# Will this change to a Trainium2 kernel pass its check?

The kernel runs 3 model parts in a row (sdxl, openelm, qwen317) on the 8 cores of one Trainium2 chip. It is written with Tile and Bass and kept as a source tree under src/, which a build step joins into one file. The check builds it, runs it in the instruction-level simulator with the race detector on, and compares the outputs with a reference. The source before the change passes.

## The change

~~~diff
--- a/src/common/mlp.py
+++ b/src/common/mlp.py
@@ -16,10 +16,10 @@
         else:
             nc.vector.scalar_tensor_tensor(out=hid[:rows, mt, :], in0=up[:rows, :], scalar=bias[:rows, 1, mt : mt + 1], in1=a[:rows, :], op0=ALU.add, op1=ALU.mult)
         yield
-def down(k, banks, outs, lhs, w, mts, cols, engines="av"):
+def down(k, banks, outs, lhs, rhs, mts, cols, engines="av"):
     for c, out in enumerate(outs):
         ps = k.bank(banks, [P, cols])
-        chain(k.nc, ps[:], ((lhs(mt, rows), w[:rows, mt, c * cols : (c + 1) * cols]) for mt, rows in enumerate(mts)))
+        chain(k.nc, ps[:], ((lhs(mt, rows), rhs(c, mt, rows)) for mt, rows in enumerate(mts)))
         k.copy(engines[c % len(engines)], out, ps[:])
         yield
 def run(work):
--- a/src/common/rows.py
+++ b/src/common/rows.py
@@ -2,21 +2,20 @@
 def project(k, ps, steps, lhs, w, width, first=True):
     half = width // 2
     for i, n in enumerate(steps):
-        left, right = lhs(n), w(n)
+        left, right = lhs(n), [w(n, j) for j in range(2)]
         for c in range(2):
             for j in range(2):
-                out, rhs = ps[64 * j : 64 * j + 64, c, :], right[:, j * width + c * half : j * width + (c + 1) * half]
+                out, rhs = ps[64 * j : 64 * j + 64, c, :], right[j][:, c * half : (c + 1) * half]
                 k.nc.tensor.matmul(out, left, rhs, start=first and i == 0, stop=i == len(steps) - 1)
 def seed(k, ps, rows):
     n = ps.shape[-1]
     for c in range(2):
         k.nc.tensor.matmul(ps[:, c, :], k.ident32[:], rows[:, c * n : (c + 1) * n], start=True, stop=False)
-def transposed(k, out, rows, blocks, stride):
+def transposed(k, out, rows, blocks):
     nc, ps = k.nc, k.bank("tr", [P, blocks, P], BF16)
     cut = (blocks + 1) // 2
     for m in range(blocks):
-        src = rows[:, m : m + blocks * (P - 1) + 1 : blocks] if stride else rows[:, m * P : (m + 1) * P]
-        nc.tensor.transpose(ps[:, m, :], src, k.ident[:])
+        nc.tensor.transpose(ps[:, m, :], rows[:, m * P : (m + 1) * P], k.ident[:])
         if m == cut - 1:
             nc.vector.tensor_copy(out[:, 0:cut, :], ps[:, 0:cut, :])
     nc.scalar.copy(out[:, cut:blocks, :], ps[:, cut:blocks, :])
--- a/src/common/stream.py
+++ b/src/common/stream.py
@@ -1,6 +1,6 @@
 from src.common.order import after
 class Stream:
-    def __init__(self, k, loads, depth=6):
+    def __init__(self, k, loads, depth=4):
         self.k, self.todo, self.count, self.gates = k, list(loads), 0, []
         self.sems = [k.tc.alloc_semaphore(f"stream{n}") for n in range(depth)]
     def gate(self, inst):
--- a/src/openelm/attn.py
+++ b/src/openelm/attn.py
@@ -30,7 +30,7 @@
     nc.vector.tensor_mul(mix[:], outs[:, :, 0:64], small[:, 4:7].unsqueeze(2).to_broadcast([P, 3, 64]))
     k.filler.take(1)
 def project(k):
-    nc, mix, mT, wA, wB = k.nc, k.tile("o_mix"), k.tile("o_mixT"), k.tile("o_woA"), k.tile("o_woB")
+    nc, mix, mT = k.nc, k.tile("o_mix"), k.tile("o_mixT")
     out = k.bank("wide", [P, cfg.PIECE])
     rows(k, out, False)
     ps = k.bank("tr", [P, 2, P], BF16)
@@ -39,14 +39,15 @@
     nc.vector.tensor_copy(mT[:, 0, :], ps[:, 0, :])
     nc.scalar.copy(mT[:64, 1, :], ps[:64, 1, :])
     for n in range(8):
-        h, count, w = n % 4, (128, 64)[n // 4], (wA, wB)[n // 4]
+        h, count = n % 4, (128, 64)[n // 4]
         for j in range(4):
-            lhs, rhs = mT[:count, n // 4, 32 * h : 32 * h + 32], w[:count, h, cfg.PIECE * j : cfg.PIECE * (j + 1)]
+            w = k.tile(f"o_wo{'AB'[n // 4]}{j // 2}")
+            lhs, rhs = mT[:count, n // 4, 32 * h : 32 * h + 32], w[:count, h, cfg.PIECE * (j % 2) : cfg.PIECE * (j % 2 + 1)]
             nc.tensor.matmul(out[32 * j : 32 * j + 32, :], lhs, rhs, start=False, stop=n == 7)
     h2, hT = k.tile("o_h2"), k.tile("o_h2T")
     rms_split(k, h2[:], out[:], k.tile("o_row_g_m")[:], cfg.EPS, cfg.WIDTH, [(k.sums[32], slice(0, cfg.PIECE))], "o_rms2")
     k.filler.take(2)
-    transposed(k, hT, h2, 3, stride=True)
+    transposed(k, hT, h2, 3)
     k.exchange.gather("o_h2T_all", hT[:].rearrange("p m c -> p (m c)"), "R p c -> S p R c")
     nc.scalar.copy(k.tile("o_x1")[:], out[:])
 
--- a/src/openelm/ffn.py
+++ b/src/openelm/ffn.py
@@ -3,13 +3,13 @@
 from src.common.linear import chain
 from src.openelm import config as cfg
 def work(k, half, banks):
-    hT, w = k.tile("o_h2T_all"), (k.tile("o_wgate"), k.tile("o_wup"))
-    hid, part, wd = k.tile(f"o_hid{half}"), k.tile(f"o_part{half}"), k.tile("o_wdown")
+    hT, hid, part = k.tile("o_h2T_all"), k.tile(f"o_hid{half}"), k.tile(f"o_part{half}")
     rhs = lambda n: hT[:, :, 32 * n + 16 * half : 32 * n + 16 * half + 16]
-    weight = lambda i, n, cols: w[i][:, n % 4, n // 4, cols]
+    weight = lambda i, n, cols: k.tile(f"o_w{('gate', 'up')[i]}{n % 4 // 2}")[:, n % 2, n // 4, cols]
+    down = lambda c, mt, rows: k.tile(f"o_wdown{c // 2}")[:rows, mt, cfg.PIECE * (c % 2) : cfg.PIECE * (c % 2 + 1)]
     acts = [k.tile(f"o_act{n}") for n in range(2)]
     yield from mlp.hidden(k, banks, hid, P, cfg.KT, rhs, weight, cfg.MTS, ACT.Silu, acts)
-    yield from mlp.down(k, banks, [part[:, j, :] for j in range(4)], lambda mt, rows: hid[:rows, mt, :], wd, cfg.MTS, cfg.PIECE)
+    yield from mlp.down(k, banks, [part[:, j, :] for j in range(4)], lambda mt, rows: hid[:rows, mt, :], down, cfg.MTS, cfg.PIECE)
     k.exchange.scatter(f"o_part_all{half}", part[:], "R (S q) j c -> S (j q) R c", dst=k.tile(f"o_part_all{half}")[0:64, :, :])
 def total(k, out, halves, group):
     ps = k.bank(group, [P, cfg.PIECE])
--- a/src/openelm/inputs.py
+++ b/src/openelm/inputs.py
@@ -20,5 +20,5 @@
     h = k.tile("o_h1")
     rms_split(k, h[:], ps[:], k.tile("o_row_g_a")[:], cfg.EPS, cfg.WIDTH, [(k.sums[32], slice(0, cfg.PIECE))], "o_rms1")
     k.filler.take(1)
-    transposed(k, k.tile("o_h1T"), h, 3, stride=True)
+    transposed(k, k.tile("o_h1T"), h, 3)
 
--- a/src/openelm/load.py
+++ b/src/openelm/load.py
@@ -2,19 +2,20 @@
 from concourse import bass
 from src.common.core import ALU, P
 from src.openelm import config as cfg
-from src.sdxl.load import blocked
+from src.sdxl.load import blocked, tiled
 def token_tables():
     c, row, key = np.arange(8)[:, None], np.arange(P)[None, :] % 32, np.arange(256)
     own = 128 * (row // 16) + 16 * c + row % 16
     keys = 128 * (key // 16 % 2) + 16 * (key // 32) + key % 16
     return own.astype(np.float32), keys.astype(np.float32)[None, :]
-def mask(k):
+def mask_inputs(k):
     nc = k.nc
     own, keys = token_tables()
     own, keys = nc.inline_tensor(own, name="o_own_tokens"), nc.inline_tensor(keys, name="o_key_tokens")
-    qtok, ktok, out = k.tile("o_qtok"), k.tile("o_ktok"), k.tile("o_mask")
-    nc.sync.dma_start(out=qtok[:], in_=own[bass.ds(k.pid, 1), :].rearrange("a p -> p a"))
-    nc.sync.dma_start(out=ktok[:], in_=keys[0, :].partition_broadcast(P))
+    nc.sync.dma_start(out=k.tile("o_qtok")[:], in_=own[bass.ds(k.pid, 1), :].rearrange("a p -> p a"))
+    nc.sync.dma_start(out=k.tile("o_ktok")[:], in_=keys[0, :].partition_broadcast(P))
+def mask(k):
+    nc, qtok, ktok, out = k.nc, k.tile("o_qtok"), k.tile("o_ktok"), k.tile("o_mask")
     nc.vector.tensor_scalar(out=out[:], in0=ktok[:], scalar1=qtok[:], scalar2=cfg.MASKED, op0=ALU.is_gt, op1=ALU.mult)
 def rope_inputs(k):
     nc, ins, raw, g = k.nc, k.ins, k.tile("o_cs_in"), k.tile("o_g_in")
@@ -56,12 +57,14 @@
     for j in range(4):
         rows = slice(j * cfg.PIECE, (j + 1) * cfg.PIECE)
         for name in ("q", "gate", "up"):
-            out.setdefault(f"o_w{name}", []).append((lambda t, j=j: t[:, j, :, :], blocked(w(name)[rows, :], 3)))
+            out.setdefault(f"o_w{name}{j // 2}", []).append((lambda t, j=j: t[:, j % 2, :, :], tiled(w(name)[rows, :])))
         for n, name in enumerate(("k", "v")):
-            out.setdefault("o_wkv", []).append((lambda t, j=j, n=n: t[:, n, j, :, :], blocked(w(name)[rows, :], 3)))
+            out.setdefault("o_wkv", []).append((lambda t, j=j, n=n: t[:, n, j, :, :], tiled(w(name)[rows, :])))
     by_head = lambda lo: w("o")[lo : lo + 256, :].rearrange("(h e) n -> e h n", e=64)
-    out["o_woA"] = [(lambda t, half=half: t[64 * half : 64 * half + 64, :, :], by_head(256 * half)) for half in range(2)]
-    out["o_woB"] = [(lambda t: t[0:64, :, :], by_head(512))]
-    out["o_wdown"] = [(lambda t: t[:, 0:3, :], w("down")[0:384, :].rearrange("(k p) n -> p k n", p=P)), (lambda t: t[0:64, 3, :], w("down")[384:448, :])]
+    for c in range(2):
+        cols = slice(c * 768, (c + 1) * 768)
+        out[f"o_woA{c}"] = [(lambda t, half=half: t[64 * half : 64 * half + 64, :, :], by_head(256 * half)[:, :, cols]) for half in range(2)]
+        out[f"o_woB{c}"] = [(lambda t: t[0:64, :, :], by_head(512)[:, :, cols])]
+        out[f"o_wdown{c}"] = [(lambda t: t[:, 0:3, :], tiled(w("down")[0:384, cols])), (lambda t: t[0:64, 3, :], w("down")[384:448, cols])]
     return out
 
--- a/src/openelm/plan.py
+++ b/src/openelm/plan.py
@@ -13,13 +13,11 @@
     region("o_halves", [2, 128], BF16, "start", "q_ffn"),
 ]
 WEIGHTS = [
-    region("o_wq", [4, 3, 768], BF16, "s_cq", "o_qkv"),
+    *[region(f"o_wq{n}", [2, 3, 768], BF16, "s_cq", "o_qkv") for n in range(2)],
     region("o_wkv", [2, 4, 3, 192], BF16, "s_cattn", "o_qkv"),
-    region("o_woA", [4, 1536], BF16, "s_co", "o_wo"),
-    region("o_woB", [4, 1536], BF16, "s_co", "o_wo"),
-    region("o_wgate", [4, 3, 448], BF16, "s_ln3", "q_ffn"),
-    region("o_wup", [4, 3, 448], BF16, "s_ln3", "q_ffn"),
-    region("o_wdown", [4, 1536], BF16, "o_kv", "q_ffn"),
+    *[region(f"o_wo{n}{c}", [4, 768], BF16, "s_co", "o_wo") for n in "AB" for c in range(2)],
+    *[region(f"o_w{n}{c}", [2, 3, 448], BF16, "s_ln3", "q_ffn") for n in ("gate", "up") for c in range(2)],
+    *[region(f"o_wdown{c}", [4, 768], BF16, "o_kv", "q_ffn") for c in range(2)],
 ]
 WORK = [
     *[region(f"o_rms{n}_small", [8], F32, s, s) for n, s in ((1, "o_in"), (2, "o_wo"))],
--- a/src/openelm/qkv.py
+++ b/src/openelm/qkv.py
@@ -1,13 +1,13 @@
 from src.common.core import ACT, ALU, BF16, P, X
 from src.openelm import config as cfg
 def run(k):
-    nc, hT, wq, wkv = k.nc, k.tile("o_h1T"), k.tile("o_wq"), k.tile("o_wkv")
+    nc, hT, wkv = k.nc, k.tile("o_h1T"), k.tile("o_wkv")
     ps = k.bank("wide", [P, 320])
     for n in range(cfg.KT):
         (m, j), lhs = divmod(n, 4), hT[:, n // 4, n % 4 * 32 : n % 4 * 32 + 32]
         last = n == cfg.KT - 1
         for u in range(4):
-            nc.tensor.matmul(ps[32 * u : 32 * u + 32, 0:192], lhs, wq[:, j, m, 192 * u : 192 * u + 192], start=n == 0, stop=False)
+            nc.tensor.matmul(ps[32 * u : 32 * u + 32, 0:192], lhs, k.tile(f"o_wq{j // 2}")[:, j % 2, m, 192 * u : 192 * u + 192], start=n == 0, stop=False)
         for u in range(4):
             v = min(u, 2)
             nc.tensor.matmul(ps[32 * u : 32 * u + 32, 192:320], lhs, wkv[:, :, j, m, 64 * v : 64 * v + 64], start=False, stop=last)
--- a/src/qwen317/ffn.py
+++ b/src/qwen317/ffn.py
@@ -12,8 +12,7 @@
     mlp.run(mlp.hidden(k, "mm", hid, P, cfg.KT, rhs, lambda i, n, cols: weight(k, i, n, cols), cfg.MTS, ACT.Silu, acts))
     ps = [k.bank("mm", [P, 512]) for _ in range(4)]
     for c in range(4):
-        cols = slice(c * 512, (c + 1) * 512)
-        chain(k.nc, ps[c][:], ((hid[:, mt, :], k.tile(f"q_wdown{mt // 3}")[:, mt % 3, cols]) for mt in range(6)))
+        chain(k.nc, ps[c][:], ((hid[:, mt, :], k.tile(f"q_wdown{c}")[:, mt, :]) for mt in range(6)))
         k.copy("av"[c % 2], part[:, c, :], ps[c][:])
     src = part[:].rearrange("p c n -> p (c n)").rearrange("p (j n) -> p j n", n=cfg.PIECE)
     k.exchange.scatter("q_part_all", src, "R (S q) j c -> S (j q) R c")
--- a/src/qwen317/inputs.py
+++ b/src/qwen317/inputs.py
@@ -18,12 +18,12 @@
     k.filler.take(3)
     hT, ps = k.tile("q_hT"), k.bank("tr", [P, 3, P], BF16)
     for m in range(3):
-        nc.tensor.transpose(ps[:, m, :], h[:, 0, m : m + 3 * (P - 1) + 1 : 3], k.ident[:])
+        nc.tensor.transpose(ps[:, m, :], h[:, 0, m * P : (m + 1) * P], k.ident[:])
     view = ps[:].rearrange("p m (j c) -> p m j c", j=4)
     nc.vector.tensor_copy(hT[:, 0:12, :].rearrange("p (m j) q -> p m j q", m=3), view[:, :, :, 0:16])
     ps = k.bank("tr", [P, 4, 64], BF16)
     for m in range(3):
-        nc.tensor.transpose(ps[:, m, :], h[0:64, 1, m : m + 3 * (P - 1) + 1 : 3], k.ident[0:64, 0:64])
+        nc.tensor.transpose(ps[:, m, :], h[0:64, 1, m * P : (m + 1) * P], k.ident[0:64, 0:64])
     nc.tensor.transpose(ps[:, 3, :], h[0:64, 1, 0:128], k.ident[0:64, 0:64])
     nc.scalar.copy(hT[:, 12:15, :], ps[:, 0:3, 0:16])
     nc.scalar.copy(hT[:, 15, :], ps[:, 3, 32:48])
--- a/src/qwen317/load.py
+++ b/src/qwen317/load.py
@@ -1,7 +1,7 @@
 import numpy as np
 from src.common.core import P
 from src.qwen317 import config as cfg
-from src.sdxl.load import blocked
+from src.sdxl.load import tiled
 def vectors(k):
     nc, g, row = k.nc, k.ins["qwen317_g_m"], k.tile("q_row")
     nc.gpsimd.memset(row[:, 1, :], 0.0)
@@ -19,9 +19,9 @@
     w, whole, out = (lambda name: k.ins[f"qwen317_w_{name}"]), (lambda t: t[:]), {}
     for name in ("gate", "up"):
         for j in range(5):
-            out[f"q_w{name}{j}"] = [(whole, blocked(w(name)[384 * j : 384 * (j + 1), :], 3))]
+            out[f"q_w{name}{j}"] = [(whole, tiled(w(name)[384 * j : 384 * (j + 1), :]))]
         out[f"q_w{name}5"] = [(lambda t: t[:, 0, :], w(name)[1920:2048, :])]
-    for c in range(2):
-        out[f"q_wdown{c}"] = [(whole, w("down")[384 * c : 384 * (c + 1), :].rearrange("(k p) n -> p k n", p=P))]
+    for c in range(4):
+        out[f"q_wdown{c}"] = [(whole, tiled(w("down")[:, 512 * c : 512 * (c + 1)]))]
     return out
 
--- a/src/qwen317/plan.py
+++ b/src/qwen317/plan.py
@@ -4,7 +4,7 @@
     region("q_weigh", [2, 128], F32, "start", "q_in"),
     region("q_row", [2, 384], BF16, "start", "q_in"),
     *[region(f"q_w{n}{j}", [3 if j < 5 else 1, 768], BF16, "o_attn" if n == "gate" else "o_ffn0", "q_ffn") for n in ("gate", "up") for j in range(6)],
-    *[region(f"q_wdown{c}", [3, 2048], BF16, "o_ffn0", "q_ffn") for c in range(2)],
+    *[region(f"q_wdown{c}", [6, 512], BF16, "o_ffn0", "q_ffn") for c in range(4)],
     region("q_rms_small", [8], F32, "q_in", "q_in"),
     region("q_rms_sq", [384], BF16, "q_in", "q_in"),
     region("q_h", [2, 384], BF16, "q_in", "q_in"),
--- a/src/schedule.py
+++ b/src/schedule.py
@@ -19,10 +19,11 @@
 from src.sdxl import ckv, crossattn, ffn, ln1, load, oproj, qkv, selfattn
 from src.sdxl.plan import REGIONS
 LOADS = [
-    "s_wk", "s_wv", "s_wq", "s_mem", "s_wckv", "s_wo0", "s_wo1", "s_wo2", "s_wo3", "s_wcq0", "s_wcq1", "s_wco0", "s_wco1",
-    "s_wgate0", "s_wgate1", "s_wup0", "s_wup1", "s_wdown",
-    "o_wq", "o_wkv", "o_woA", "o_woB", "o_wgate", "o_wup", "o_wdown",
-    *[f"q_w{n}{j}" for n in ("gate", "up") for j in range(6)], "q_wdown0", "q_wdown1",
+    "s_wk", "s_wv", "s_wq", "s_mem", "s_wckv", *[f"s_wo{g}" for g in range(4)],
+    *[f"s_w{n}{j}{c}" for n in ("cq", "co") for j in range(2) for c in range(2)],
+    *[f"s_w{n}{j}" for n in ("gate", "up", "down") for j in range(2)],
+    "o_wq0", "o_wq1", "o_wkv", "o_woA0", "o_woA1", "o_woB0", "o_woB1", *[f"o_w{n}{c}" for n in ("gate", "up", "down") for c in range(2)],
+    *[f"q_w{n}{j}" for n in ("gate", "up") for j in range(6)], *[f"q_wdown{c}" for c in range(4)],
 ]
 def at(k, stage):
     k.arena.now = AT[stage]
@@ -40,8 +41,9 @@
     k.stream.pump(until="s_wckv")
     load.own_rows(k)
     load.rows(k, ["b_o", "g_c", "b_c", "b_co"])
+    o_load.mask_inputs(k)
+    o_load.rope_inputs(k)
     at(k, "s_ln1")
-    o_load.rope_inputs(k)
     load.rows(k, ["g_m", "b_m", "b_down"])
     o_load.vectors(k)
     q_load.vectors(k)
--- a/src/sdxl/ckv.py
+++ b/src/sdxl/ckv.py
@@ -13,14 +13,16 @@
     chain(nc, ps[:], ((memT[:, kt, :], w[:, :, kt, :]) for kt in range(cfg.SRC_KT)))
     own = k.tile("s_ckv")
     nc.vector.tensor_copy(own[:], ps[:])
-    k.exchange.gather("s_ckv_all", own[:], "R p t c -> S p t (R c)")
+    k.exchange.gather("s_ckv_all", own[:].rearrange("p t c -> p (t c)"), "R p c -> S p R c", dst=k.tile("s_ckv_all")[:].rearrange("p r t c -> p r (t c)"))
 def turn(k):
-    nc, every, kcT, V = k.nc, k.tile("s_ckv_all"), k.tile("s_kcT"), k.tile("s_Vc")
+    nc, every, kcT, V, keys, values = k.nc, *(k.tile(f"s_{n}") for n in ("ckv_all", "kcT", "Vc", "ck", "cv"))
     nc.gpsimd.memset(V[:, :, 64:65], 1.0)
+    for t, (engine, out) in enumerate(((nc.scalar.copy, keys), (nc.gpsimd.tensor_copy, values))):
+        engine(out[:].rearrange("p (r c) -> p r c", r=8), every[:, :, t, :])
     for n, (lo, hi) in enumerate(((0, 5), (5, 10))):
         ps = k.bank("tr", [P, 5, P], BF16)
         for t in range(lo, hi):
-            nc.tensor.transpose(ps[:, t - lo, :], every[:, 0, t * P : (t + 1) * P], k.ident[:])
+            nc.tensor.transpose(ps[:, t - lo, :], keys[:, t * P : (t + 1) * P], k.ident[:])
         nc.scalar.copy(kcT[:, lo:hi, :], ps[:])
-    nc.gpsimd.tensor_copy(V[:, :, 0:64], every[:, 1, :].rearrange("p (h e) -> p h e", e=64))
+    nc.gpsimd.tensor_copy(V[:, :, 0:64], values[:].rearrange("p (h e) -> p h e", e=64))
 
--- a/src/sdxl/crossattn.py
+++ b/src/sdxl/crossattn.py
@@ -5,10 +5,10 @@
 def queries(k):
     nc, h2T, qc, ps = k.nc, k.tile("s_h2T"), k.tile("s_qc"), rows_bank(k)
     steps = [(j, m) for j in range(2) for m in range(5)]
-    project(k, ps, steps, lambda n: h2T[:, n[1], 64 * n[0] : 64 * n[0] + 64], lambda n: k.tile(f"s_wcq{n[0]}")[:, n[1], :], cfg.SPLIT)
+    project(k, ps, steps, lambda n: h2T[:, n[1], 64 * n[0] : 64 * n[0] + 64], lambda n, j: k.tile(f"s_wcq{n[0]}{j}")[:, n[1], :], cfg.SPLIT)
     nc.scalar.activation(qc[:, 0:320], ps[:, 0, :], ACT.Copy, scale=cfg.SCALE)
     nc.vector.tensor_scalar_mul(qc[:, 320:640], ps[:, 1, :], cfg.SCALE)
-    transposed(k, k.tile("s_qcT"), qc, 5, stride=False)
+    transposed(k, k.tile("s_qcT"), qc, 5)
 def scores(k, s):
     nc, qcT, kcT, pc, cmax = k.nc, k.tile("s_qcT"), k.tile("s_kcT"), k.tile("s_Pc"), k.tile("s_cmax")
     view = k.bank("row", [P, 2, 512])[:].rearrange("p a (m q) -> p (a m) q", q=P)
@@ -44,6 +44,6 @@
     mix(k, 1)
     x2 = rows_bank(k)
     seed(k, x2, k.tile("s_x1b"))
-    transposed(k, k.tile("s_mixcT"), k.tile("s_mixc"), 5, stride=True)
+    transposed(k, k.tile("s_mixcT"), k.tile("s_mixc"), 5)
     return x2
 
--- a/src/sdxl/ffn.py
+++ b/src/sdxl/ffn.py
@@ -8,7 +8,7 @@
     layer_norm_pair(k, h3[:], x2, k.tile("s_row_g_m")[:], k.tile("s_row_b_m")[:], cfg.EPS, "s_ln3")
     ps = k.bank("tr", [P, 5, P], BF16)
     for m in range(5):
-        nc.tensor.transpose(ps[:, m, :], h3[:, m : m + 5 * (P - 1) + 1 : 5], k.ident[:])
+        nc.tensor.transpose(ps[:, m, :], h3[:, m * P : (m + 1) * P], k.ident[:])
     for par in (1, 0):
         own = k.tile(f"s_h3T{par}")
         src = ps[:].rearrange("p m (j h r q) -> p (m j) h r q", j=2, h=2, r=2)[:, :, :, par, :]
@@ -23,10 +23,11 @@
     acts = [k.tile(f"s_act{n}") for n in range(2)]
     yield from mlp.hidden(k, banks, hid, 256, cfg.KT, rhs, weight, [P] * cfg.HT, ACT.Gelu_apprx_tanh, acts, bias)
 def down(k, par, banks):
-    hid, part, w = k.tile(f"s_hid{par}"), k.tile(f"s_part{par}"), k.tile("s_wdown")
+    hid, part = k.tile(f"s_hid{par}"), k.tile(f"s_part{par}")
     for half in range(2):
-        outs = [part[:, j, half, :] for j in range(4)]
-        yield from mlp.down(k, banks, outs, lambda mt, rows: hid[:, mt, half * P : (half + 1) * P], w, [P] * cfg.HT, cfg.QUARTER)
+        lhs = lambda mt, rows: hid[:, mt, half * P : (half + 1) * P]
+        rhs = lambda c, mt, rows: k.tile(f"s_wdown{c // 2}")[:, mt, c % 2 * 320 : c % 2 * 320 + 320]
+        yield from mlp.down(k, banks, [part[:, j, half, :] for j in range(4)], lhs, rhs, [P] * cfg.HT, cfg.QUARTER)
     k.exchange.scatter(f"s_part_all{par}", part[:].rearrange("p j h c -> p (j h) c"), "R (S q) a c -> S (a q) R c")
 def begin(k, par, group):
     ps, x2b = k.bank(group, [P, cfg.QUARTER]), k.tile("s_x2b")
--- a/src/sdxl/load.py
+++ b/src/sdxl/load.py
@@ -30,6 +30,11 @@
             k.nc.sync.dma_start(out=row[64 * j : 64 * j + 64, :], in_=src.partition_broadcast(64))
 def blocked(ap, m):
     return ap.rearrange("(p m) n -> p m n", m=m)
+def tiled(ap):
+    return ap.rearrange("(m p) n -> p m n", p=P)
+def cut(part, ap, pieces):
+    n = ap.shape[-1] // pieces
+    return [(lambda t, c=c: part(t)[:, c], ap[..., c * n : (c + 1) * n]) for c in range(pieces)]
 def weights(k):
     w = lambda name: k.ins[f"sdxl_w_{name}"]
     whole = lambda t: t[:]
@@ -38,10 +43,15 @@
     out["s_wckv"] = [(lambda t, n=n: t[:, n, :, :], blocked(w(name), 16)) for n, name in enumerate(("ck", "cv"))]
     for g in range(4):
         src = w("o")[g * 320 : (g + 1) * 320, :]
-        out[f"s_wo{g}"] = [(lambda t: t[:, 0:2, :], blocked(src[0:256, :], 2)), (lambda t: t[0:64, 2, :], src[256:320, :])]
+        out[f"s_wo{g}"] = cut(lambda t: t[:, :, 0:2, :], tiled(src[0:256, :]), 2) + cut(lambda t: t[0:64, :, 2, :], src[256:320, :], 2)
     for j in range(2):
-        for name in ("cq", "co", "gate", "up"):
-            out[f"s_w{name}{j}"] = [(whole, blocked(w(name)[j * cfg.SPLIT : (j + 1) * cfg.SPLIT, :], 5))]
-    out["s_wdown"] = [(whole, w("down").rearrange("(k p) n -> p k n", p=P))]
+        rows = slice(j * cfg.SPLIT, (j + 1) * cfg.SPLIT)
+        for name in ("cq", "co"):
+            for c, (part, src) in enumerate(cut(whole, tiled(w(name)[rows, :]), 2)):
+                out[f"s_w{name}{j}{c}"] = [(whole, src)]
+        for name in ("gate", "up"):
+            out[f"s_w{name}{j}"] = [(whole, tiled(w(name)[rows, :]))]
+    for c in range(2):
+        out[f"s_wdown{c}"] = [(whole, tiled(w("down")[:, c * cfg.SPLIT : (c + 1) * cfg.SPLIT]))]
     return out
 
--- a/src/sdxl/oproj.py
+++ b/src/sdxl/oproj.py
@@ -16,20 +16,20 @@
     for kt in range(3):
         rows = 128 if kt < 2 else 64
         for r in range(8):
-            src = got[0:32, r, kt : kt + 255 : 2] if kt < 2 else got[0:32, r, 256:320]
+            src = got[0:32, r, kt * P : kt * P + rows]
             nc.tensor.transpose(ps[:rows, kt, 32 * r : 32 * r + 32], src, k.ident[0:32, 0:32])
         k.copy("vav"[kt], mix[:rows, kt, :], ps[:rows, kt, :])
     rows = lambda n: 128 if n[0] < 2 else 64
     lhs = lambda n: mix[: rows(n), n[0], 64 * n[1] : 64 * n[1] + 64]
-    weight = lambda n: k.tile(f"s_wo{n[1]}")[: rows(n), n[0], :]
+    weight = lambda n, j: k.tile(f"s_wo{n[1]}")[: rows(n), j, n[0], :]
     project(k, x1, [(kt, g) for kt in range(3) for g in range(4)], lhs, weight, cfg.SPLIT, first=False)
     h2 = k.tile("s_h2")
     layer_norm_pair(k, h2[:], x1, k.tile("s_row_g_c")[:], k.tile("s_row_b_c")[:], cfg.EPS, "s_ln2", meanwhile=lambda: ckv.turn(k))
-    transposed(k, k.tile("s_h2T"), h2, 5, stride=True)
+    transposed(k, k.tile("s_h2T"), h2, 5)
     view = lambda ap: ap.rearrange("p (c n) -> p c n", c=2)
     nc.vector.tensor_add(view(k.tile("s_x1b")[:]), x1, view(k.tile("s_row_b_co")[:]))
 def cross_out(k, x2):
     mT = k.tile("s_mixcT")
     steps = [(j, m) for j in range(2) for m in range(5)]
-    project(k, x2, steps, lambda n: mT[:, n[1], 64 * n[0] : 64 * n[0] + 64], lambda n: k.tile(f"s_wco{n[0]}")[:, n[1], :], cfg.SPLIT, first=False)
+    project(k, x2, steps, lambda n: mT[:, n[1], 64 * n[0] : 64 * n[0] + 64], lambda n, j: k.tile(f"s_wco{n[0]}{j}")[:, n[1], :], cfg.SPLIT, first=False)
 
--- a/src/sdxl/plan.py
+++ b/src/sdxl/plan.py
@@ -24,11 +24,11 @@
     *[region(f"s_w{n}", [10, 320], BF16, "start", "s_qkv") for n in "qkv"],
     region("s_mem", [2048], BF16, "start", "s_ckv"),
     region("s_wckv", [2, 16, 160], BF16, "start", "s_ckv"),
-    *[region(f"s_wo{g}", [3, 1280], BF16, "start", "s_oproj") for g in range(4)],
-    *[region(f"s_wcq{j}", [5, 1280], BF16, "s_qkv", "s_cq") for j in range(2)],
-    *[region(f"s_wco{j}", [5, 1280], BF16, "s_attn", "s_co") for j in range(2)],
+    *[region(f"s_wo{g}", [2, 3, 640], BF16, "start", "s_oproj") for g in range(4)],
+    *[region(f"s_wcq{j}{c}", [5, 640], BF16, "s_qkv", "s_cq") for j in range(2) for c in range(2)],
+    *[region(f"s_wco{j}{c}", [5, 640], BF16, "s_attn", "s_co") for j in range(2) for c in range(2)],
     *[region(f"s_w{n}{j}", [5, 640], BF16, "s_attn", "o_wo") for n in ("gate", "up") for j in range(2)],
-    region("s_wdown", [5, 1280], BF16, "s_cq", "o_wo"),
+    *[region(f"s_wdown{c}", [5, 640], BF16, "s_cq", "o_wo") for c in range(2)],
 ]
 WORK = [
     *[region(f"s_xt{t}", [1280], BF16, "start", "s_ln1") for t in range(2)],
@@ -47,7 +47,8 @@
     region("s_mixO", [3, 256], BF16, "s_oproj", "s_oproj"),
     region("s_memT", [16, 128], BF16, "s_ckv", "s_ckv"),
     region("s_ckv", [2, 160], BF16, "s_ckv", "s_ckv"),
-    region("s_ckv_all", [2, 1280], BF16, "start", "s_cattn"),
+    region("s_ckv_all", [8, 2, 160], BF16, "start", "s_cattn"),
+    *[region(f"s_c{n}", [1280], BF16, "s_oproj", "s_oproj") for n in "kv"],
     region("s_kcT", [10, 128], BF16, "s_oproj", "s_cattn"),
     region("s_Vc", [20, 65], BF16, "s_oproj", "s_cattn"),
     region("s_xb", [640], F32, "s_ckv", "s_oproj"),
~~~

## Review

The diff lowers the default depth of Stream in src/common/stream.py from 6 to 4 and splits many weight tiles into more loads. How does Stream use its semaphores per load, what does a load wait for before it is issued, and what do gates order?

~~~text
$ cat -n src/common/stream.py | sed -n '1,60p'
1	from src.common.order import after
2	class Stream:
3	    def __init__(self, k, loads, depth=6):
4	        self.k, self.todo, self.count, self.gates = k, list(loads), 0, []
5	        self.sems = [k.tc.alloc_semaphore(f"stream{n}") for n in range(depth)]
6	    def gate(self, inst):
7	        self.gates = [inst]
8	    def start(self):
9	        k, (name, parts) = self.k, self.todo.pop(0)
10	        tile, sem = k.tile(name), self.sems[self.count % len(self.sems)]
11	        self.count += 1
12	        with k.tc.tile_critical(name=f"load_{name}", done={(sem, 16 * len(parts)): [tile]}) as section:
13	            for part, src in parts:
14	                k.nc.sync.dma_start(out=part(tile), in_=src).then_inc(sem, 16)
15	        for inst in self.gates:
16	            after(k.tc, section, inst, "the stream pauses for an exchange")
17	    def pump(self, until=None):
18	        k = self.k
19	        while self.todo and k.arena.regions[self.todo[0][0]].first <= k.arena.now:
20	            name = self.todo[0][0]
21	            self.start()
22	            if name == until:
23	                break
~~~

Each load takes one of depth semaphores in turn, adds 16 per part, and declares done at 16 times the parts. The schedule hunk calls mask_inputs and moves rope_inputs before the s_ln1 stage. In which order does src/schedule.py pump the loads, set stages and call the moved functions?

~~~text
$ cat -n src/schedule.py | sed -n '1,80p'
1	from src.common import consts
2	from src.common.arena import Arena
3	from src.common.core import Core
4	from src.common.exchange import Exchange
5	from src.common.mlp import run
6	from src.common.order import Filler
7	from src.common.stages import AT
8	from src.common.stream import Stream
9	from src.openelm import attn as o_attn
10	from src.openelm import ffn as o_ffn
11	from src.openelm import inputs as o_inputs
12	from src.openelm import load as o_load
13	from src.openelm import plan as o_plan
14	from src.openelm import qkv as o_qkv
15	from src.qwen317 import ffn as q_ffn
16	from src.qwen317 import inputs as q_inputs
17	from src.qwen317 import load as q_load
18	from src.qwen317 import plan as q_plan
19	from src.sdxl import ckv, crossattn, ffn, ln1, load, oproj, qkv, selfattn
20	from src.sdxl.plan import REGIONS
21	LOADS = [
22	    "s_wk", "s_wv", "s_wq", "s_mem", "s_wckv", "s_wo0", "s_wo1", "s_wo2", "s_wo3", "s_wcq0", "s_wcq1", "s_wco0", "s_wco1",
23	    "s_wgate0", "s_wgate1", "s_wup0", "s_wup1", "s_wdown",
24	    "o_wq", "o_wkv", "o_woA", "o_woB", "o_wgate", "o_wup", "o_wdown",
25	    *[f"q_w{n}{j}" for n in ("gate", "up") for j in range(6)], "q_wdown0", "q_wdown1",
26	]
27	def at(k, stage):
28	    k.arena.now = AT[stage]
29	    k.stream.pump()
30	def sdxl(k):
31	    k.arena.set_banks(tr=(0, 1), mm=(2, 3, 4, 5), acc=(6, 7), stat=(7,), row=(2, 4), warm=(6,))
32	    load.columns(k)
33	    consts.early(k)
34	    qkv.prepare(k)
35	    k.exchange.open(["s_kv_peer", "s_mix_all", "s_ckv_all"])
36	    k.stream.start()
37	    k.pid = k.nc.sync.partition_id()
38	    load.x_tiles(k)
39	    consts.late(k)
40	    k.stream.pump(until="s_wckv")
41	    load.own_rows(k)
42	    load.rows(k, ["b_o", "g_c", "b_c", "b_co"])
43	    at(k, "s_ln1")
44	    o_load.rope_inputs(k)
45	    load.rows(k, ["g_m", "b_m", "b_down"])
46	    o_load.vectors(k)
47	    q_load.vectors(k)
48	    ln1.run(k)
49	    at(k, "s_qkv")
50	    qkv.run(k)
51	    at(k, "s_attn")
52	    selfattn.attend(k)
53	    at(k, "s_ckv")
54	    ckv.project(k)
55	    x1 = oproj.begin(k)
56	    o_load.rope(k)
57	    o_load.mask(k)
58	    at(k, "s_oproj")
59	    oproj.self_out(k, x1)
60	    k.exchange.open(["s_h3T_all1", "s_h3T_all0", "s_part_all1"])
61	    at(k, "s_cq")
62	    crossattn.queries(k)
63	    at(k, "s_cattn")
64	    x2 = crossattn.attend(k)
65	    at(k, "s_co")
66	    oproj.cross_out(k, x2)
67	    at(k, "s_ln3")
68	    ffn.norm_and_gather(k, x2)
69	    at(k, "s_ffn1")
70	    k.arena.set_banks(tr=(0, 1), mm=(4, 5, 2, 3), wide=(6,), stat=(7,))
71	    y1 = ffn.begin(k, 1, "wide")
72	    run(ffn.hidden(k, 1, "mm"))
73	    run(ffn.down(k, 1, "mm"))
74	    at(k, "s_red1")
75	    k.arena.set_banks(tr=(0, 1), mm=(2, 3, 6), bg=(4, 5), wide=(6, 3), acc=(7,), stat=(7,))
76	    k.filler.add(ffn.background(k, 0, "bg"))
77	    k.filler.take(4)
78	    ffn.reduce(k, 1, y1)
79	def openelm(k):
80	    k.exchange.open(["o_kvT_all", "s_part_all0", "s_y_all1", "o_h2T_all", "o_part_all0", "q_hT_all"])
~~~

The schedule shows the change calling mask_inputs and rope_inputs while the stage is still start; whether their tiles exist then is not shown. The hazards so far are reuse of four stream semaphores, tile lifetimes, placement of resized regions, and the s_ckv_all gather. How does the Arena of line 2 place regions, check stages and order successive owners of bytes?

~~~text
$ cat -n src/common/arena.py | sed -n '1,75p'
1	from concourse import mybir
2	SBUF_BYTES = 188 * 1024
3	BANKS = 8
4	BANK_BYTES = 2048
5	SIZES = {mybir.dt.float32: 4, mybir.dt.bfloat16: 2}
6	class Region:
7	    def __init__(self, name, shape, dtype, first, last, offset=None):
8	        self.name, self.shape, self.dtype, self.first, self.last, self.offset = name, shape, dtype, first, last, offset
9	        size = SIZES[dtype]
10	        for n in shape[1:]:
11	            size *= n
12	        self.bytes = -(-size // 32) * 32
13	    def meets(self, other):
14	        return self.first <= other.last and other.first <= self.last
15	def pack(regions, capacity=SBUF_BYTES):
16	    placed = [r for r in regions if r.offset is not None]
17	    for r in sorted(regions, key=lambda r: (r.first - r.last - 1) * r.bytes):
18	        if r.offset is not None:
19	            continue
20	        busy = sorted((o.offset, o.offset + o.bytes) for o in placed if o.meets(r))
21	        at = 0
22	        for lo, hi in busy:
23	            if at + r.bytes <= lo:
24	                break
25	            at = max(at, hi)
26	        assert at + r.bytes <= capacity, f"no room for {r.name} ({r.bytes} bytes, stages {r.first} to {r.last}) at {at}"
27	        r.offset = at
28	        placed.append(r)
29	    return {r.name: r for r in regions}
30	class Arena:
31	    def __init__(self, sbuf, psum, regions):
32	        self.sbuf, self.psum, self.regions, self.now, self.serial = sbuf, psum, pack(regions), 0, 0
33	        self.banks, self.turn = {}, {}
34	    def tile(self, name):
35	        r = self.regions[name]
36	        assert r.first <= self.now <= r.last, f"{name} is planned for stages {r.first} to {r.last}, not {self.now}"
37	        return self.sbuf.tile(list(r.shape), r.dtype, name=name, offset=r.offset)
38	    def set_banks(self, **groups):
39	        self.banks, self.turn = groups, dict.fromkeys(groups, 0)
40	    def bank(self, group, shape, dtype=mybir.dt.float32):
41	        choice = self.banks[group]
42	        first = choice[self.turn[group] % len(choice)]
43	        self.turn[group] += 1
44	        self.serial += 1
45	        return self.psum.tile(list(shape), dtype, name=f"{group}_{self.serial}", offset=first * BANK_BYTES)
~~~

Lines 15 to 29 place larger lifetime-times-bytes regions first, at the lowest gap, and assert against 188 * 1024 bytes; tile asserts that the stage lies within the lifetime. Successive owners are ordered elsewhere. The diff resizes regions in src/sdxl/plan.py and adds s_ck and s_cv: which bytes, lifetimes and stages does that plan give?

~~~text
$ cat -n src/sdxl/plan.py | sed -n '1,80p'
1	from src.common.arena import Region
2	from src.common.core import BF16, F32, P
3	from src.common.stages import AT
4	def region(name, shape, dtype, first, last):
5	    return Region(name, [P, *shape], dtype, AT[first], AT[last])
6	ROWS = ["b_o", "g_c", "b_c", "b_co", "g_m", "b_m", "b_down"]
7	CONSTANTS = [
8	    region("ident", [128], BF16, "start", "end"),
9	    region("ident32", [128], F32, "start", "s_co"),
10	    region("zeros", [512], BF16, "start", "end"),
11	    region("minus_half", [1], F32, "start", "end"),
12	    region("group_sums", [2, 128], F32, "start", "end"),
13	    region("spread", [4, 128], F32, "start", "o_ffn0"),
14	]
15	SMALL = [
16	    region("s_cols", [2, 10], BF16, "start", "s_qkv"),
17	    region("s_cols32", [2, 10], F32, "start", "s_qkv"),
18	    region("s_bias", [2, 5], BF16, "start", "s_ln1"),
19	    region("s_bias32", [2, 5], F32, "start", "end"),
20	    *[region(f"s_row_{n}", [640], BF16, "start", "s_ln3") for n in ROWS],
21	    region("s_xown", [640], BF16, "start", "s_oproj"),
22	]
23	WEIGHTS = [
24	    *[region(f"s_w{n}", [10, 320], BF16, "start", "s_qkv") for n in "qkv"],
25	    region("s_mem", [2048], BF16, "start", "s_ckv"),
26	    region("s_wckv", [2, 16, 160], BF16, "start", "s_ckv"),
27	    *[region(f"s_wo{g}", [3, 1280], BF16, "start", "s_oproj") for g in range(4)],
28	    *[region(f"s_wcq{j}", [5, 1280], BF16, "s_qkv", "s_cq") for j in range(2)],
29	    *[region(f"s_wco{j}", [5, 1280], BF16, "s_attn", "s_co") for j in range(2)],
30	    *[region(f"s_w{n}{j}", [5, 640], BF16, "s_attn", "o_wo") for n in ("gate", "up") for j in range(2)],
31	    region("s_wdown", [5, 1280], BF16, "s_cq", "o_wo"),
32	]
33	WORK = [
34	    *[region(f"s_xt{t}", [1280], BF16, "start", "s_ln1") for t in range(2)],
35	    *[region(f"s_xn{t}", [1280], BF16, "s_ln1", "s_ln1") for t in range(2)],
36	    *[region(f"s_ln1_small{t}", [32], F32, "s_ln1", "s_ln1") for t in range(2)],
37	    region("s_hT", [10, 256], BF16, "s_ln1", "s_qkv"),
38	    region("s_QT", [3, 256], BF16, "s_qkv", "s_attn"),
39	    region("s_kv", [1418], BF16, "start", "s_attn"),
40	    region("s_kv_peer", [1418], BF16, "start", "s_attn"),
41	    *[region(f"s_P{n}", [512], BF16, "s_attn", "s_attn") for n in range(4)],
42	    *[region(f"s_PT{n}", [4, 128], BF16, "s_attn", "s_attn") for n in range(3)],
43	    region("s_nmax", [10], F32, "s_attn", "s_attn"),
44	    region("s_rec", [10], F32, "s_attn", "s_attn"),
45	    region("s_mix", [2, 320], BF16, "s_attn", "s_attn"),
46	    region("s_mix_all", [8, 320], BF16, "start", "s_oproj"),
47	    region("s_mixO", [3, 256], BF16, "s_oproj", "s_oproj"),
48	    region("s_memT", [16, 128], BF16, "s_ckv", "s_ckv"),
49	    region("s_ckv", [2, 160], BF16, "s_ckv", "s_ckv"),
50	    region("s_ckv_all", [2, 1280], BF16, "start", "s_cattn"),
51	    region("s_kcT", [10, 128], BF16, "s_oproj", "s_cattn"),
52	    region("s_Vc", [20, 65], BF16, "s_oproj", "s_cattn"),
53	    region("s_xb", [640], F32, "s_ckv", "s_oproj"),
54	    region("s_x1b", [640], F32, "s_oproj", "s_co"),
55	    region("s_ln2_small", [32], F32, "s_oproj", "s_oproj"),
56	    region("s_ln2_t", [640], F32, "s_oproj", "s_oproj"),
57	    region("s_h2", [640], BF16, "s_oproj", "s_oproj"),
58	    region("s_h2T", [5, 128], BF16, "s_oproj", "s_cq"),
59	    region("s_qc", [640], BF16, "s_cq", "s_cq"),
60	    region("s_qcT", [5, 128], BF16, "s_cq", "s_cattn"),
61	    region("s_cmax", [10], F32, "s_cattn", "s_cattn"),
62	    region("s_crec", [10], F32, "s_cattn", "s_cattn"),
63	    region("s_Pc", [10, 128], BF16, "s_cattn", "s_cattn"),
64	    region("s_PcT", [10, 128], BF16, "s_cattn", "s_cattn"),
65	    region("s_mixc", [640], BF16, "s_cattn", "s_cattn"),
66	    region("s_mixcT", [5, 128], BF16, "s_cattn", "s_co"),
67	    region("s_ln3_small", [32], F32, "s_ln3", "s_ln3"),
68	    region("s_ln3_t", [640], F32, "s_ln3", "s_ln3"),
69	    region("s_h3", [640], BF16, "s_ln3", "s_ln3"),
70	    region("s_x2b", [640], F32, "s_ln3", "o_ffn0"),
71	    *[region(f"s_h3T{par}", [10, 32], BF16, "s_ln3", "s_ffn1") for par in range(2)],
72	    region("s_h3T_all1", [8, 320], BF16, "s_oproj", "s_ffn1"),
73	    region("s_h3T_all0", [8, 320], BF16, "s_oproj", "o_wo"),
74	    *[region(f"s_act{n}", [256], BF16, "s_ffn1", "o_wo") for n in range(2)],
75	    region("s_hid1", [5, 256], BF16, "s_ffn1", "s_ffn1"),
76	    region("s_hid0", [5, 256], BF16, "s_red1", "o_wo"),
77	    region("s_part1", [4, 2, 320], BF16, "s_ffn1", "s_red1"),
78	    region("s_part_all1", [8, 320], BF16, "s_oproj", "s_red1"),
79	    region("s_part0", [4, 2, 320], BF16, "s_red1", "o_ffn0"),
80	    region("s_part_all0", [8, 320], BF16, "s_red1", "o_ffn0"),
~~~

The plan shows s_ckv_all living from start to s_cattn, and s_oproj already holding wo, wcq, wco, gate and up when s_ck and s_cv add 2560 bytes each (1280 times 2). Packing is open. From the hunk in src/openelm/plan.py: which lifetimes do o_qtok, o_ktok, o_cs_in and o_g_in have, and which split weights lie beside s_ck and s_cv?

~~~text
$ cat -n src/openelm/plan.py | sed -n '1,70p'
1	from src.common.core import BF16, F32
2	from src.sdxl.plan import region
3	SMALL = [
4	    region("o_cs_in", [64], BF16, "start", "s_oproj"),
5	    region("o_cs32", [64], F32, "s_ckv", "s_oproj"),
6	    region("o_g_in", [2, 64], BF16, "start", "s_oproj"),
7	    region("o_rope", [2, 4, 64], F32, "s_ckv", "o_qkv"),
8	    region("o_qtok", [1], F32, "start", "s_oproj"),
9	    region("o_ktok", [256], F32, "start", "s_oproj"),
10	    region("o_mask", [256], F32, "s_ckv", "o_attn"),
11	    region("o_row_g_a", [384], BF16, "start", "o_in"),
12	    region("o_row_g_m", [384], BF16, "start", "o_wo"),
13	    region("o_halves", [2, 128], BF16, "start", "q_ffn"),
14	]
15	WEIGHTS = [
16	    region("o_wq", [4, 3, 768], BF16, "s_cq", "o_qkv"),
17	    region("o_wkv", [2, 4, 3, 192], BF16, "s_cattn", "o_qkv"),
18	    region("o_woA", [4, 1536], BF16, "s_co", "o_wo"),
19	    region("o_woB", [4, 1536], BF16, "s_co", "o_wo"),
20	    region("o_wgate", [4, 3, 448], BF16, "s_ln3", "q_ffn"),
21	    region("o_wup", [4, 3, 448], BF16, "s_ln3", "q_ffn"),
22	    region("o_wdown", [4, 1536], BF16, "o_kv", "q_ffn"),
23	]
24	WORK = [
25	    *[region(f"o_rms{n}_small", [8], F32, s, s) for n, s in ((1, "o_in"), (2, "o_wo"))],
26	    *[region(f"o_rms{n}_sq", [384], BF16, s, s) for n, s in ((1, "o_in"), (2, "o_wo"))],
27	    region("o_h1", [384], BF16, "o_in", "o_in"),
28	    region("o_h1T", [3, 128], BF16, "o_in", "o_qkv"),
29	    region("o_sq", [4, 64], F32, "o_qkv", "o_qkv"),
30	    region("o_qk_small", [16], F32, "o_qkv", "o_qkv"),
31	    *[region(f"o_{n}", [4, 64], F32, "o_qkv", "o_qkv") for n in ("xr", "t1", "t2")],
32	    region("o_qkv", [5, 64], BF16, "o_qkv", "o_kv"),
33	    region("o_QT", [12, 32], BF16, "o_kv", "o_attn"),
34	    region("o_kvT", [128], BF16, "o_kv", "o_kv"),
35	    region("o_kvT_all", [8, 96], BF16, "s_red1", "o_attn"),
36	    region("o_vT", [3, 256], BF16, "o_attn", "o_attn"),
37	    region("o_V", [2, 3, 65], BF16, "o_in", "o_attn"),
38	    *[region(f"o_s{n}", [256], F32, "o_attn", "o_attn") for n in range(3)],
39	    *[region(f"o_p{n}", [256], BF16, "o_attn", "o_attn") for n in range(3)],
40	    region("o_small", [8], F32, "o_attn", "o_attn"),
41	    region("o_pT", [6, 128], BF16, "o_attn", "o_attn"),
42	    region("o_mix", [3, 64], BF16, "o_attn", "o_wo"),
43	    region("o_mixT", [2, 128], BF16, "o_wo", "o_wo"),
44	    region("o_h2", [384], BF16, "o_wo", "o_wo"),
45	    region("o_h2T", [3, 128], BF16, "o_wo", "o_wo"),
46	    region("o_x1", [384], F32, "o_wo", "q_ffn"),
47	    region("o_h2T_all", [8, 384], BF16, "s_red1", "q_ffn"),
48	    *[region(f"o_act{n}", [128], BF16, "o_ffn0", "q_ffn") for n in range(2)],
49	    region("o_hid0", [4, 128], BF16, "o_ffn0", "o_ffn0"),
50	    region("o_hid1", [4, 128], BF16, "o_ffn0", "q_ffn"),
51	    region("o_part0", [4, 384], BF16, "o_ffn0", "o_red0"),
52	    region("o_part1", [4, 384], BF16, "o_ffn0", "q_ffn"),
53	    region("o_part_all0", [8, 384], BF16, "s_red1", "q_ffn"),
54	    region("o_part_all1", [8, 384], BF16, "q_in", "q_ffn"),
55	    region("o_y0", [384], BF16, "o_red0", "q_in"),
56	    region("o_y", [384], BF16, "q_ffn", "end"),
57	    region("o_y_all", [8, 384], BF16, "q_in", "end"),
58	]
59	REGIONS = SMALL + WEIGHTS + WORK
~~~

o_qtok, o_ktok, o_cs_in and o_g_in start at start, so calling mask_inputs and rope_inputs early passes the assertion in tile; the printed plans place both s_ck and s_cv at s_oproj only, packing still open. Stream line 12 passes done with semaphore counts to tile_critical. Where does the library define tile_critical and handle done, the thresholds, and reuse of one semaphore?

~~~text
$ grep -rnE 'def tile_critical|\bdone\b|def alloc_semaphore|class .*Critical|critical_sem|external_sem' lib/concourse
(library or docs, not printed)
~~~

The search pointed to lib/concourse/tile_rust.pyi, with tile_critical at line 849 and its done argument at line 854. Stream semaphores are the hazard that these lines decide. Are the thresholds of done relative or absolute, does a section reusing one of four semaphores wait for the earlier section's loads, and who waits before readers or later writers?

~~~text
$ cat -n lib/concourse/tile_rust.pyi | sed -n '845,924p'
(library or docs, not printed)
~~~

The stub shows done mapping a semaphore and a count to tiles, but nothing of count bases, reuse or waits, so those questions remain. The next text to search is docs, for the same argument name. Do those pages state whether counts are relative and what a later section on the same semaphore must wait for?

~~~text
$ grep -rnE 'done=|done`|`done|semaphore.*(again|reuse|shared|two sections|earlier section|next section)' docs
(library or docs, not printed)
~~~

The search pointed to lines 135 to 162 of docs/trainium-docs/programming-models/02-tile.md: done counts run from the section's entry, and sections may share a semaphore. That leaves the case where an earlier load is still in flight on one of four semaphores. Which waits guard a section on a shared semaphore, and what is left to the kernel?

~~~text
$ cat -n docs/trainium-docs/programming-models/02-tile.md | sed -n '138,166p'
(library or docs, not printed)
~~~

Line 147 makes counts relative to entry, and line 157 holds back an increment of the body on a listed semaphore while the count of the section before it is still short (line 174 excepts increments from other cores), so four semaphores can delay these loads but lose no count. The ckv hunk passes gather a flattened source, a new pattern and dst. How do gather and open in src/common/exchange.py (imported at schedule line 4) use pattern, dst, semaphores and the stream gate?

~~~text
$ cat -n src/common/exchange.py | sed -n '1,80p'
1	from concourse import mybir
2	from concourse.replica_groups import get_cc_xor_peer_info
3	from src.common.core import CORES
4	GROUPS = [list(range(CORES))]
5	class Exchange:
6	    def __init__(self, k):
7	        self.k, self.block, self.cc, self.sems = k, None, None, {}
8	    def open(self, names):
9	        self.close()
10	        tiles = [self.k.tile(n) for n in names]
11	        self.block = self.k.tc.collective(replica_groups=GROUPS, shared_outs=[t[:] for t in tiles], sems=len(names))
12	        self.cc = self.block.__enter__()
13	        self.sems = dict(zip(names, self.cc.sems))
14	    def close(self):
15	        if self.block is not None:
16	            self.block.__exit__(None, None, None)
17	            self.block = None
18	    def _broadcast(self, name, src, dst, **form):
19	        dst = self.k.tile(name)[:] if dst is None else dst
20	        inc = self.cc.remote_dma_broadcast_einops(dst, src, remote_sem=self.sems[name], **form)
21	        return self.cc.wait_inc(self.sems[name], inc, acquire=[dst])
22	    def gather(self, name, src, pattern, dst=None):
23	        return self._broadcast(name, src, dst, repeat=pattern)
24	    def scatter(self, name, src, pattern, dst=None):
25	        return self._broadcast(name, src, dst, rearrange=pattern)
26	    def swap(self, name, src):
27	        dst, sem = self.k.tile(name)[:], self.sems[name]
28	        for arm in self.k.tc.SwitchCoreId([mybir.EngineType.Pool], n=128):
29	            peer = get_cc_xor_peer_info(arm.logical, 1)
30	            self.cc.remote_dma(dst, src, remote_sem=sem, pid=peer.peer_pid, routing_id=peer.peer_routing_id, dma_engine_mask=peer.peer_dma_mask)
31	        return self.cc.wait_inc(sem, bin(peer.peer_dma_mask).count("1"), acquire=[dst])
~~~

Gather takes a supplied dst and calls wait_inc once with acquire on it, so the flattened form keeps its guard; no stream gate appears there. Packing and stale callers remain. From the plan and rows.py hunks: which q_ and remaining s_ regions exist, in what order do stages run, and which calls of transposed, mlp.down, rows project and Ellipsis slicing exist?

~~~text
$ grep -rnE 'region\(f?"(q_|s_y|s_ffn|s_red)|REGIONS *=|^STAGES|^AT *=|"s_ln1", *"s_qkv", *"|s_ln1 s_qkv|[^_.]transposed\(|mlp\.down\(|[^.a-z]project\(k, |\[\.\.\., |stream\.gate\(' src
src/sdxl/crossattn.py:8:    project(k, ps, steps, lambda n: h2T[:, n[1], 64 * n[0] : 64 * n[0] + 64], lambda n: k.tile(f"s_wcq{n[0]}")[:, n[1], :], cfg.SPLIT)
src/sdxl/crossattn.py:11:    transposed(k, k.tile("s_qcT"), qc, 5, stride=False)
src/sdxl/crossattn.py:47:    transposed(k, k.tile("s_mixcT"), k.tile("s_mixc"), 5, stride=True)
src/sdxl/plan.py:81:    region("s_y1", [320], BF16, "s_red1", "o_wo"),
src/sdxl/plan.py:82:    region("s_y_all1", [8, 320], BF16, "s_red1", "q_in"),
src/sdxl/plan.py:83:    region("s_y0", [320], BF16, "o_wo", "q_in"),
src/sdxl/plan.py:84:    region("s_y_all0", [8, 320], BF16, "q_in", "end"),
src/sdxl/plan.py:86:REGIONS = CONSTANTS + SMALL + WEIGHTS + WORK
src/sdxl/ffn.py:29:        yield from mlp.down(k, banks, outs, lambda mt, rows: hid[:, mt, half * P : (half + 1) * P], w, [P] * cfg.HT, cfg.QUARTER)
src/sdxl/oproj.py:25:    project(k, x1, [(kt, g) for kt in range(3) for g in range(4)], lhs, weight, cfg.SPLIT, first=False)
src/sdxl/oproj.py:28:    transposed(k, k.tile("s_h2T"), h2, 5, stride=True)
src/sdxl/oproj.py:34:    project(k, x2, steps, lambda n: mT[:, n[1], 64 * n[0] : 64 * n[0] + 64], lambda n: k.tile(f"s_wco{n[0]}")[:, n[1], :], cfg.SPLIT, first=False)
src/qwen317/plan.py:3:REGIONS = [
src/qwen317/plan.py:4:    region("q_weigh", [2, 128], F32, "start", "q_in"),
src/qwen317/plan.py:5:    region("q_row", [2, 384], BF16, "start", "q_in"),
src/qwen317/plan.py:6:    *[region(f"q_w{n}{j}", [3 if j < 5 else 1, 768], BF16, "o_attn" if n == "gate" else "o_ffn0", "q_ffn") for n in ("gate", "up") for j in range(6)],
src/qwen317/plan.py:7:    *[region(f"q_wdown{c}", [3, 2048], BF16, "o_ffn0", "q_ffn") for c in range(2)],
src/qwen317/plan.py:8:    region("q_rms_small", [8], F32, "q_in", "q_in"),
src/qwen317/plan.py:9:    region("q_rms_sq", [384], BF16, "q_in", "q_in"),
src/qwen317/plan.py:10:    region("q_h", [2, 384], BF16, "q_in", "q_in"),
src/qwen317/plan.py:11:    region("q_hT", [16, 16], BF16, "q_in", "q_in"),
src/qwen317/plan.py:12:    region("q_hT_all", [8, 256], BF16, "s_red1", "q_ffn"),
src/qwen317/plan.py:13:    region("q_x", [256], BF16, "q_in", "q_out"),
src/qwen317/plan.py:14:    *[region(f"q_act{n}", [128], BF16, "q_ffn", "q_ffn") for n in range(2)],
src/qwen317/plan.py:15:    region("q_hid", [6, 128], BF16, "q_ffn", "q_ffn"),
src/qwen317/plan.py:16:    region("q_part", [4, 512], BF16, "q_ffn", "q_out"),
src/qwen317/plan.py:17:    region("q_part_all", [8, 256], BF16, "q_in", "q_out"),
src/qwen317/plan.py:18:    region("q_y", [256], BF16, "q_out", "q_out"),
src/qwen317/plan.py:19:    region("q_y_all", [8, 256], BF16, "q_in", "end"),
src/common/stages.py:2:    "start", "s_ln1", "s_qkv", "s_attn", "s_ckv", "s_oproj", "s_cq", "s_cattn", "s_co", "s_ln3", "s_ffn1",
src/common/stages.py:5:AT = {name: n for n, name in enumerate(ORDER)}
src/common/rows.py:2:def project(k, ps, steps, lhs, w, width, first=True):
src/common/rows.py:14:def transposed(k, out, rows, blocks, stride):
src/openelm/inputs.py:23:    transposed(k, k.tile("o_h1T"), h, 3, stride=True)
src/openelm/attn.py:49:    transposed(k, hT, h2, 3, stride=True)
src/openelm/plan.py:59:REGIONS = SMALL + WEIGHTS + WORK
src/openelm/ffn.py:12:    yield from mlp.down(k, banks, [part[:, j, :] for j in range(4)], lambda mt, rows: hid[:rows, mt, :], wd, cfg.MTS, cfg.PIECE)
~~~

That list showed the callers that the diff edits, no line calling stream.gate or slicing with a leading Ellipsis, and stages up to s_ffn1; the rest of the stage order was not printed. The changed down generators fetch weight tiles lazily. Which later stages follow from src/schedule.py, and are background s_wdown0 and s_wdown1 steps finished by o_wo, and o_wdown steps by q_ffn?

~~~text
$ cat -n src/schedule.py | sed -n '79,140p'
79	def openelm(k):
80	    k.exchange.open(["o_kvT_all", "s_part_all0", "s_y_all1", "o_h2T_all", "o_part_all0", "q_hT_all"])
81	    at(k, "o_in")
82	    k.nc.gpsimd.memset(k.tile("o_V")[:, :, :, 64:65], 1.0)
83	    o_inputs.run(k)
84	    at(k, "o_qkv")
85	    o_qkv.run(k)
86	    at(k, "o_kv")
87	    o_qkv.share_kv(k)
88	    at(k, "o_attn")
89	    o_attn.attend(k)
90	    at(k, "o_wo")
91	    o_attn.project(k)
92	    k.filler.drain()
93	    ffn.send_out(k, 1)
94	    y0 = ffn.begin(k, 0, "bg")
95	    at(k, "o_ffn0")
96	    run(o_ffn.work(k, 0, "mm"))
97	    k.filler.add(o_ffn.work(k, 1, "bg"))
98	    ffn.reduce(k, 0, y0)
99	    k.filler.take(5)
100	    at(k, "o_red0")
101	    o_ffn.total(k, k.tile("o_y0"), (0,), "wide")
102	    at(k, "q_in")
103	    q_inputs.run(k)
104	    q_inputs.residual(k)
105	def qwen(k):
106	    k.exchange.open(["o_part_all1", "s_y_all0", "q_part_all", "q_y_all", "o_y_all"])
107	    k.filler.drain()
108	    at(k, "q_ffn")
109	    ffn.send_out(k, 0)
110	    ffn.store(k, 1)
111	    k.arena.set_banks(tr=(0, 1), mm=(2, 3, 6, 7), bg=(4, 5), wide=(0, 1))
112	    q_ffn.run(k)
113	    o_ffn.send_out(k)
114	    at(k, "q_out")
115	    q_ffn.finish(k)
116	    ffn.store(k, 0)
117	    o_ffn.store(k)
118	    q_ffn.store(k)
119	def run_all(tc, ins, outs):
120	    k = Core(tc, ins, outs)
121	    with tc.sbuf_pool(name="arena", bufs=1) as sbuf, tc.psum_pool(name="banks", bufs=1) as psum, tc.manual_schedule():
122	        k.arena = Arena(sbuf, psum, REGIONS + o_plan.REGIONS + q_plan.REGIONS)
123	        loads = {**load.weights(k), **o_load.weights(k), **q_load.weights(k)}
124	        k.stream = Stream(k, [(name, loads[name]) for name in LOADS])
125	        k.exchange, k.filler = Exchange(k), Filler()
126	        sdxl(k)
127	        openelm(k)
128	        qwen(k)
129	        k.exchange.close()
~~~

Schedule lines 92 and 107 drain the background work inside the lifetimes of s_wdown0, s_wdown1, o_wdown0 and o_wdown1, so the lazy fetches hold; stages.py stayed partly unread, its order likely that of the at calls. At s_oproj, the 10240 bytes that s_wckv (2 * 16 * 160 * 2) leaves after s_ckv hold s_ck and s_cv. Does the changed kernel pass?

## Verdict

1. The change splits weights, reorders contraction rows, copies gathered K and V into s_ck and s_cv, moves mask and rope loads earlier, and cuts stream semaphores from six to four.
2. Semaphores: stream.py line 12 counts per section. Tile page lines 147 and 157 start counts at entry and hold back an increment of the body on a listed semaphore while the count of the section before it is still short, other cores' increments excepted (line 174). One, two, four or eight parts add 16, 32, 64 or 128, as declared. The grep over src for stream.gate( found none.
3. Memory: pack orders by lifetime times bytes. s_wckv (start to s_ckv, 10240 bytes) lies at 25600, after the gate and up tiles (4 * 6400). o_wq0 takes 25600 only from s_cq, so s_ck and s_cv (2 * 2560) fit there at s_oproj. Worked through with the stage order of schedule.py, the packing likely stays below 192512 (188 * 1024).
4. Early tiles o_qtok, o_ktok, o_cs_in and o_g_in live from start. Drains at schedule lines 92 and 107 keep lazy fetches in time.
5. Gather: exchange.py lines 18 to 21 keep wait_inc with acquire on dst, whose view covers s_ckv_all; both copies read it afterwards.
6. Heaviest risk, values: each transposed block m now holds columns m * 128 + p, and tiled weights give the same rows in the sdxl, openelm and qwen317 hunks.
7. Open: stages.py was partly unread, and Ellipsis slicing in cut was not checked in the library; both likely hold. Outcome: passes.

Forecast: passes.

## The check

~~~text
tile_stack_sdxl_openelm_qwen317.py: 35 modules, 1266 lines
Relative error of output 0 in the simulator: 4.711e-03
Relative error of output 1 in the simulator: 5.932e-03
Relative error of output 2 in the simulator: 6.980e-03
1 passed
~~~

## What the pass rests on

The changed kernel passed, with relative errors of 4.711e-03, 5.932e-03 and 6.980e-03. Stream line 12 declares 16 per part, and s_wo now has four parts, so that count guards readers and the next user of the shared semaphore. The next text is 02-tile.md after line 166: what does the page leave to the kernel when a listed value is below the body's additions?

~~~text
$ cat -n docs/trainium-docs/programming-models/02-tile.md | sed -n '166,186p'
(library or docs, not printed)
~~~

The page, at line 168, has a body add exactly its largest listed value on every path. Line 161 has the compile stop where Tile can count a departure from that, and line 166 leaves mistakes that are not caught to a race or a hang. The contraction row order was the heaviest risk in the verdict: the transposes and the weight loads changed it together. Does returning just the sdxl gate and up loads to the old row order give wrong values?

The row order of tiled in src/sdxl/load.py matches the transpose of s_h3 in src/sdxl/ffn.py, where block m now takes columns m * 128 + p. No wait enforces that pairing. With blocked and 5, partition p of block m holds row 5 * p + m of the gate and up weights, while the hidden state holds feature m * 128 + p. Shapes, bytes, parts and semaphore counts stay as they are, so the kernel should build and run without a race, and its feed-forward products should pair the wrong features, giving wrong values.

~~~diff
--- a/src/sdxl/load.py
+++ b/src/sdxl/load.py
@@ -50,7 +50,7 @@
             for c, (part, src) in enumerate(cut(whole, tiled(w(name)[rows, :]), 2)):
                 out[f"s_w{name}{j}{c}"] = [(whole, src)]
         for name in ("gate", "up"):
-            out[f"s_w{name}{j}"] = [(whole, tiled(w(name)[rows, :]))]
+            out[f"s_w{name}{j}"] = [(whole, blocked(w(name)[rows, :], 5))]
     for c in range(2):
         out[f"s_wdown{c}"] = [(whole, tiled(w("down")[:, c * cfg.SPLIT : (c + 1) * cfg.SPLIT]))]
     return out
~~~

Wrong values: the build and the simulator run should complete with no race, deadlock or bad read, and the comparison should fail on the sdxl output, likely output 0, with a relative error far above 4.711e-03.

~~~text
tile_stack_sdxl_openelm_qwen317.py: 35 modules, 1266 lines
Relative error of output 0 in the simulator: 6.877e-01
Relative error of output 1 in the simulator: 7.271e-01
Relative error of output 2 in the simulator: 7.687e-01
E   AssertionError: relative error 6.877263e-01 > 2e-2 in output 0
E   assert 0.6877262769613212 < 0.02
1 failed
~~~

## Why

In src/sdxl/ffn.py block m of the s_h3 transpose now takes columns m * 128 + p, and tiled in src/sdxl/load.py gives the rows of each s_wgate and s_wup tile in the same order. The passing run had errors of 4.711e-03, 5.932e-03 and 6.980e-03; returning just those loads to blocked gave 6.877e-01, 7.271e-01 and 7.687e-01, and the check failed at output 0. That isolates this pairing. The runs do not isolate the other reordered weights, the four stream semaphores, the packing of s_ck and s_cv, or the gather into s_ckv_all.

In these runs, gate and up rows in the order of the transposed s_h3 features held, as in the earlier source with strided columns and blocked rows, while returning the weight side alone to blocked failed.

Read before the verdict: src/common/stream.py:1-60, src/schedule.py:1-80, src/common/arena.py:1-75, src/sdxl/plan.py:1-80, src/openelm/plan.py:1-70, lib/concourse/tile_rust.pyi:845-924, docs/trainium-docs/programming-models/02-tile.md:138-166, src/common/exchange.py:1-80, src/schedule.py:79-140.
